# Will this change to a Trainium2 kernel pass its check?

The kernel runs 3 model parts in a row (gemma270, modernb, openelm) on the 8 cores of one Trainium2 chip. It is written with Tile and Bass and kept as a source tree under src/, which a build step joins into one file. The check builds it, runs it in the instruction-level simulator with the race detector on, and compares the outputs with a reference. The source before the change passes.

## The change

~~~diff
--- a/src/common/consts.py
+++ b/src/common/consts.py
@@ -39,7 +39,7 @@
     core.nc.gpsimd.dma_start(out=core.tile("where")[:], in_=tokens.own(core, table[:, :, :], core.pool_pid))
 def mine_load(core):
     table = core.nc.inline_tensor(np.repeat(np.eye(CORES, dtype=np.float32)[:, None, :], P, axis=1), name="mine")
-    return core.tile("mine"), [((slice(0, P),), tokens.own(core, table[:, :, :]))]
+    return core.tile("mine"), [((slice(0, P),), tokens.own(core, table[:, :, :], core.pool_pid))]
 def table_load(core):
     table = core.nc.inline_tensor(np.concatenate([rotation(), owners()], axis=1), name="tables")
     return core.tile("tables"), [((slice(0, P),), table[:, :])]
--- a/src/common/stream.py
+++ b/src/common/stream.py
@@ -8,6 +8,11 @@
         self.sems = [core.tc.alloc_semaphore(f"load{i}") for i in range(RING)]
         self.count = 0
         self.held = []
+    def aside(self, queue, name, tile, pieces):
+        sem = self.core.tc.alloc_semaphore(name)
+        with self.core.tc.tile_critical(name=name, done={(sem, 16 * len(pieces)): [tile]}):
+            for place, src in pieces:
+                queue.dma_start(out=tile[place], in_=src).then_inc(sem, 16)
     def into(self, tile, pieces):
         nc = self.core.nc
         pieces = [cut for place, src in pieces for cut in short_rows(tile[place], src)]
--- a/src/common/warm.py
+++ b/src/common/warm.py
@@ -5,14 +5,14 @@
 class Warm:
     def __init__(self, core):
         self.core = core
-        self.out = None
+        self.zeros = None
     def fill(self, last, ns):
-        core = self.core
-        zeros = core.tile("zeros")
-        if self.out is None:
-            self.out = core.arena.bank(BANK, [BANK_F32])
-            core.nc.vector.memset(zeros[:], 0.0)
-        for _ in range(round(ns / COLUMN_NS / BANK_F32)):
-            mm = core.nc.tensor.matmul(self.out[:, 0:BANK_F32], core.tile("ident")[:], zeros[:], start=True, stop=True)
+        core, n = self.core, round(ns / COLUMN_NS / BANK_F32)
+        if self.zeros is None:
+            self.zeros = core.tile("zeros")
+            core.nc.vector.memset(self.zeros[:], 0.0)
+        out = core.arena.bank(BANK, [BANK_F32]) if n else None
+        for _ in range(n):
+            mm = core.nc.tensor.matmul(out[:, 0:BANK_F32], core.tile("ident")[:], self.zeros[:], start=True, stop=True)
             after(core, mm, last)
 
--- a/src/gemma270/config.py
+++ b/src/gemma270/config.py
@@ -17,7 +17,7 @@
         self.score_banks, self.turn_banks, self.mix_bank = banks["scores"], banks["turn"], banks["mix"]
         self.out_bank, self.sum_bank, self.query_banks = banks["out"], banks["sums"], banks["queries"]
 A = Group("A", 0, 64, 4, scores=(4, 5), turn=(0, 1), mix=6, out=3, sums=3, queries=(6,))
-B = Group("B", 64, 96, 2, scores=(4, 5, 6), turn=(0, 1), mix=2, out=2, sums=1, queries=(6, 2))
+B = Group("B", 64, 96, 2, scores=(4, 5, 6, 7), turn=(0, 1), mix=2, out=2, sums=1, queries=(6, 2))
 GROUPS = (A, B)
 HIDDEN_BANKS = (0, 1)
 KEY_BANK, VALUE_BANK = 4, 5
--- a/src/gemma270/ffn.py
+++ b/src/gemma270/ffn.py
@@ -7,8 +7,8 @@
         self.core, self.i, self.g = core, i, g
         self.acc, self.sums = output_bank(core, g)
         self.last = self.product = None
-    def add(self):
-        add_normed(self.core, self.g, self.acc, self.sums, self.last, G_M2 + 5 * self.i, self.core.tile(f"g{self.i}.eps2{self.g.tag}"))
+    def add(self, warm=True):
+        add_normed(self.core, self.g, self.acc, self.sums, self.last, G_M2 + 5 * self.i, self.core.tile(f"g{self.i}.eps2{self.g.tag}"), warm)
     def down(self, f):
         core, s, n = self.core, f"g{self.i}.", self.g.size
         hid, w = core.tile(s + "hid" + self.g.tag), core.stream[f"{s}w_down{f // 4}"]
--- a/src/gemma270/project.py
+++ b/src/gemma270/project.py
@@ -8,13 +8,13 @@
     bank = core.arena.bank(g.out_bank, [DIM_TILES * n])
     own = g.sum_bank == g.out_bank
     return view(bank, DIM_TILES, n), bank[:, DIM_TILES * n : (DIM_TILES + 1) * n] if own else None
-def add_normed(core, g, ps, sums, last, first_gain, plus=None):
+def add_normed(core, g, ps, sums, last, first_gain, plus=None, warm=True):
     n, x, v = g.size, core.tile("g.x" + g.tag), core.nc.vector
     shape = [P, DIM_TILES, n]
     sums = core.arena.bank(g.sum_bank, [n])[:, 0:n] if sums is None else sums
-    core.warm.fill(last, 500)
+    core.warm.fill(last, 500 * warm)
     done = norms.column_sums(core, sums, norms.squares(core, ps, [DIM_TILES, n]), DIM_TILES)
-    core.warm.fill(done, 1500)
+    core.warm.fill(done, 1500 * warm)
     z = core.tmp("work_a", shape, F32)
     v.tensor_tensor(z[:], ps, core.gain_block(first_gain, DIM_TILES, n), ALU.mult)
     r = norms.rstd(core, sums, DIM, EPS, plus=plus)
--- a/src/modernb/load.py
+++ b/src/modernb/load.py
@@ -3,7 +3,7 @@
 from src.common.hw import ALU, BF16, NEG
 from src.modernb.config import TOKENS, WINDOW
 def loads(core):
-    own = lambda name: tokens.own(core, core.ins[f"modernb_{name}"].rearrange("(i r) f -> r i f", r=8))
+    own = lambda name: tokens.own(core, core.ins[f"modernb_{name}"].rearrange("(i r) f -> r i f", r=8), core.pool_pid)
     return core.tile("m.turn_raw"), [((slice(0, TOKENS), j), own(name)) for j, name in enumerate(("cos", "sin"))]
 def to_columns(core):
     turn, nc = core.tile("m.turn_rows"), core.nc
--- a/src/schedule.py
+++ b/src/schedule.py
@@ -37,20 +37,21 @@
     g_load.key_positions(core)
     m_load.key_positions(core)
     x, turn = g_load.loads(core)
-    gains = core.tile("gain_rows")
-    for place, src in consts.gain_pieces(0, g_config.early_gains(core.ins)):
-        core.nc.scalar.dma_start(out=gains[place], in_=src)
+    stream, nc = core.stream, core.nc
+    gains = core.tile("gain_rows"), core.tile("gain_rows2")
+    stream.aside(nc.scalar, "gains", gains[0], consts.gain_pieces(0, g_config.early_gains(core.ins)))
+    rows = g_config.late_gains(core.ins) + m_config.gain_rows(core.ins) + o_config.gain_rows(core.ins)
+    stream.aside(nc.scalar, "late_gains", gains[1], consts.gain_pieces(18, rows))
     consts.where(core)
+    for name, load in (("angles", m_load.loads(core)), ("tables", consts.table_load(core)), ("mine", consts.mine_load(core))):
+        stream.aside(nc.gpsimd, name, *load)
     weights = g_plan.weights(core.ins, 0)
-    core.stream.run([x, weights[0], turn, *weights[1:4], *late_loads(core)])
+    stream.run([x, weights[0], turn, *weights[1:4]])
     g_load.x_to_columns(core)
-    consts.gain_columns(core, gains, 0, 18)
+    consts.gain_columns(core, gains[0], 0, 18)
     root = 640.0**0.5
     scale_gains(core, [(g_config.G_A, 10, root, root), (g_config.G_KN, 4, 16.0, 0.0)])
     g_load.turns_to_columns(core)
-def late_loads(core):
-    rows = g_config.late_gains(core.ins) + m_config.gain_rows(core.ins) + o_config.gain_rows(core.ins)
-    return [(core.tile("gain_rows2"), consts.gain_pieces(18, rows)), m_load.loads(core), consts.table_load(core), consts.mine_load(core)]
 def late_gains(core):
     consts.gain_columns(core, core.tile("gain_rows2"), 18, 88)
     root = 640.0**0.5
@@ -66,7 +67,6 @@
     g_qkv.keys_values(core, 0, A, ex)
     sent, matmul = g_qkv.keys_values(core, 0, B, ex)
     ex.close()
-    core.stream.hold(core.tile("g0.keysB"), core.tile("g0.valsB"))
     core.stream.run([*g_plan.weights(core.ins, 0)[4:], *g_plan.weights(core.ins, 1), keys, *m_plan.weights(core.ins)])
     g_qkv.tables(core, 0, "q")
     with behind(core, matmul), as_written(core, "PE"):
@@ -83,12 +83,11 @@
 def first_layer(core):
     g_attend.attend(core, 0, A)
     g_project.project_out(core, 0, A)
-    ffn = Ffn(core, 0, A).run(0, 8)
+    ffn = Ffn(core, 0, A).run(0, 16)
     with behind(core, ffn.last):
         g_attend.attend(core, 0, B)
-    ffn.run(8, 16)
     g_project.project_out(core, 0, B)
-    ffn.add()
+    ffn.add(warm=False)
     core.ex = g_qkv.exchange(core, 1)
     g_qkv.tables(core, 1)
     g_qkv.keys_values(core, 1, A, core.ex)
@@ -105,7 +104,7 @@
     ffn = Ffn(core, 1, A).run(0, 16)
     with behind(core, ffn.last):
         g_attend.attend(core, 1, B)
-    ffn.add()
+    ffn.add(warm=False)
     g_output.finish(core, A)
     g_project.project_out(core, 1, B)
     ffn = Ffn(core, 1, B).run(0, 16)
@@ -125,8 +124,9 @@
     with behind(core, *last):
         for n in range(5):
             o_cache.key_columns(core, n)
+    core.stream.run(weights[:3])
     core.stream.hold(core.tile("m.keys"), core.tile("m.vals"))
-    core.stream.run([*o_plan.cache(core)[1:], *weights])
+    core.stream.run([*o_plan.cache(core)[1:], *weights[3:]])
     m_attend.attend(core)
     g_output.send(core, B, (0, 1))
     m_project.project_out(core)
~~~

## Review

The change moves loads to other queues, changes how the warm-up fill takes its bank tile, widens a bank list and reorders streams. In which order do loads and holds run in src/schedule.py?

~~~text
$ cat -n src/schedule.py | sed -n '1,80p'
1	from src.common import consts, core as core_module
2	from src.common.arena import Arena, Buf
3	from src.common.hw import BF16, F32
4	from src.common.order import as_written, behind
5	from src.common.stream import Stream
6	from src.gemma270 import attend as g_attend, config as g_config, load as g_load, output as g_output, plan as g_plan, project as g_project, qkv as g_qkv
7	from src.gemma270.config import A, B
8	from src.gemma270.ffn import Ffn
9	from src.modernb import attend as m_attend, config as m_config, ffn as m_ffn, load as m_load, output as m_output, plan as m_plan, project as m_project, qkv as m_qkv
10	from src.openelm import attend as o_attend, cache as o_cache, config as o_config, ffn as o_ffn, output as o_output, plan as o_plan, project as o_project, qkv as o_qkv
11	STAGES = ["load"] + g_plan.STAGES[:10] + ["late"] + g_plan.STAGES[10:]
12	STAGES += ["o.cache", "m.qkv", "m.att", "m.out", "m.ffn", "o.qkv", "o.att", "o.out", "o.ffn", "end"]
13	def buffers():
14	    shared = [
15	        Buf("tables", [132], F32, "load", "late"),
16	        Buf("gain_rows", [128], BF16, "load", "load", parts=18),
17	        Buf("gain_rows2", [128], BF16, "load", "late", parts=70),
18	        Buf("gains", [88], F32, "load", "end"),
19	        Buf("ident", [128], BF16, "load", "end"),
20	        Buf("ones", [128], BF16, "load", "end"),
21	        Buf("zeros", [512], BF16, "load", "end"),
22	        Buf("head_ones", [128], BF16, "load", "end"),
23	        Buf("turn", [128], BF16, "late", "end"),
24	        Buf("owner", [4], BF16, "late", "end"),
25	        Buf("mine", [8], F32, "load", "end"),
26	        Buf("where", [2], F32, "load", "late"),
27	        Buf("eps", [8], F32, "load", "end"),
28	    ]
29	    return shared + g_plan.buffers() + m_plan.buffers() + o_plan.buffers()
30	def scale_gains(core, parts):
31	    g = core.tile("gains")
32	    for first, count, scale, shift in parts:
33	        consts.affine(core, g[:, first : first + count], g[:, first : first + count], scale, shift)
34	def begin(core):
35	    core.act.want("Exp")
36	    consts.make(core)
37	    g_load.key_positions(core)
38	    m_load.key_positions(core)
39	    x, turn = g_load.loads(core)
40	    gains = core.tile("gain_rows")
41	    for place, src in consts.gain_pieces(0, g_config.early_gains(core.ins)):
42	        core.nc.scalar.dma_start(out=gains[place], in_=src)
43	    consts.where(core)
44	    weights = g_plan.weights(core.ins, 0)
45	    core.stream.run([x, weights[0], turn, *weights[1:4], *late_loads(core)])
46	    g_load.x_to_columns(core)
47	    consts.gain_columns(core, gains, 0, 18)
48	    root = 640.0**0.5
49	    scale_gains(core, [(g_config.G_A, 10, root, root), (g_config.G_KN, 4, 16.0, 0.0)])
50	    g_load.turns_to_columns(core)
51	def late_loads(core):
52	    rows = g_config.late_gains(core.ins) + m_config.gain_rows(core.ins) + o_config.gain_rows(core.ins)
53	    return [(core.tile("gain_rows2"), consts.gain_pieces(18, rows)), m_load.loads(core), consts.table_load(core), consts.mine_load(core)]
54	def late_gains(core):
55	    consts.gain_columns(core, core.tile("gain_rows2"), 18, 88)
56	    root = 640.0**0.5
57	    scale_gains(core, [(g_config.G_A2, 30, root, root), (m_config.G_A, 24, 768.0**0.5, 0.0), (o_config.G_M, 12, 1536.0**0.5, 0.0), (o_config.G_KN, 1, 8.0, 0.0)])
58	def late_tables(core):
59	    consts.unpack_tables(core)
60	    m_load.to_columns(core)
61	    m_load.mask(core)
62	def gemma(core):
63	    keys, _ = o_plan.cache(core)
64	    ex = g_qkv.exchange(core, 0)
65	    g_qkv.tables(core, 0, "k")
66	    g_qkv.keys_values(core, 0, A, ex)
67	    sent, matmul = g_qkv.keys_values(core, 0, B, ex)
68	    ex.close()
69	    core.stream.hold(core.tile("g0.keysB"), core.tile("g0.valsB"))
70	    core.stream.run([*g_plan.weights(core.ins, 0)[4:], *g_plan.weights(core.ins, 1), keys, *m_plan.weights(core.ins)])
71	    g_qkv.tables(core, 0, "q")
72	    with behind(core, matmul), as_written(core, "PE"):
73	        _, turned = g_qkv.queries(core, 0, A)
74	        last = g_qkv.queries(core, 0, B)
75	    with behind(core, turned, sent):
76	        g_load.mask(core)
77	    with behind(core, *last, sent):
78	        late_gains(core)
79	    first = first_layer(core)
80	    with behind(core, first.last, first.product):
~~~

The preceding lines of src/schedule.py showed the early load order but not the stream's mechanics. How do run, into, hold and the load semaphores in src/common/stream.py order a DMA against the tile's earlier and later users?

~~~text
$ cat -n src/common/stream.py | sed -n '1,70p'
1	from src.common.order import as_written
2	RING = 6
3	ROW = 512
4	class Stream:
5	    def __init__(self, core):
6	        self.core = core
7	        self.tiles = {}
8	        self.sems = [core.tc.alloc_semaphore(f"load{i}") for i in range(RING)]
9	        self.count = 0
10	        self.held = []
11	    def into(self, tile, pieces):
12	        nc = self.core.nc
13	        pieces = [cut for place, src in pieces for cut in short_rows(tile[place], src)]
14	        sem = self.sems[self.count % RING]
15	        self.count += 1
16	        with self.core.tc.tile_critical(name=f"load{self.count}", done={(sem, 16 * len(pieces)): [tile]}):
17	            if self.held:
18	                nc.sync.keepalive_nop([nc.sync.lower_ap(t[:]) for t in self.held])
19	                self.held = []
20	            for dst, src in pieces:
21	                nc.sync.dma_start(out=dst, in_=src).then_inc(sem, 16)
22	    def load(self, name, source, shape, parts=128):
23	        t = self.core.arena.chunk(name, shape, parts=parts)
24	        self.into(t, source if isinstance(source, list) else [((slice(0, parts),), source)])
25	        self.tiles[name] = t
26	    def run(self, loads):
27	        with as_written(self.core, "SP"):
28	            for x in loads:
29	                self.into(*x) if len(x) == 2 else self.load(*x)
30	    def hold(self, *tiles):
31	        self.held += tiles
32	    def __getitem__(self, name):
33	        return self.tiles[name]
34	def short_rows(dst, src):
35	    n = src.shape[-1]
36	    if n < 2 * ROW:
37	        return [(dst, src)]
38	    at = lambda t, c: t[(*[slice(None)] * (len(t.shape) - 1), slice(c, min(c + ROW, n)))]
39	    return [(at(dst, c), at(src, c)) for c in range(0, n, ROW)]
40	def rows_of(ap, tiles):
41	    return ap.rearrange("(k p) n -> p k n", k=tiles)
~~~

The lines of src/common/stream.py showed run under as_written "SP" with six ring semaphores, and a held list emitted as a keepalive before the next load; aside has neither. They also showed chunks taken from the arena at load time. How does src/common/arena.py place buffers and banks?

~~~text
$ cat -n src/common/arena.py | sed -n '1,80p'
1	from src.common.hw import BANK_BYTES, BANK_F32, BF16, F32, P, width
2	SBUF_BYTES = 207 * 1024
3	SCRATCH_BYTES = 29 * 1024
4	class Buf:
5	    def __init__(self, name, shape, dtype, first, last, parts=P):
6	        self.name, self.shape, self.dtype, self.first, self.last, self.parts = name, list(shape), dtype, first, last, parts
7	        size = width(dtype)
8	        for n in shape:
9	            size *= n
10	        self.bytes = -(-size // 32) * 32
11	        self.offset = None
12	def lay_out(bufs, stages):
13	    order = {s: i for i, s in enumerate(stages)}
14	    top, done = 0, []
15	    for b in sorted(bufs, key=lambda b: -b.bytes):
16	        lo, hi = order[b.first], order[b.last]
17	        assert lo <= hi, b.name
18	        near = sorted((d for d in done if order[d.first] <= hi and order[d.last] >= lo), key=lambda d: d.offset)
19	        at = 0
20	        for d in near:
21	            if at + b.bytes <= d.offset:
22	                break
23	            at = max(at, d.offset + d.bytes)
24	        b.offset = at
25	        done.append(b)
26	        top = max(top, at + b.bytes)
27	    return top
28	class Arena:
29	    def __init__(self, tc, stack, bufs, stages):
30	        self.bufs = {b.name: b for b in bufs}
31	        assert len(self.bufs) == len(bufs)
32	        self.fixed = lay_out(bufs, stages)
33	        self.ring_bytes = (SBUF_BYTES - SCRATCH_BYTES - self.fixed) // 64 * 64
34	        print("bytes: fixed", self.fixed, "ring", self.ring_bytes)
35	        assert self.ring_bytes > 0
36	        self.sbuf = stack.enter_context(tc.sbuf_pool(name="arena", bufs=1))
37	        self.psum = stack.enter_context(tc.psum_pool(name="banks", bufs=1))
38	        self.at = 0
39	        self.count = 0
40	        self.tiles = {}
41	    def tile(self, name):
42	        if name not in self.tiles:
43	            b = self.bufs[name]
44	            self.tiles[name] = self.sbuf.tile([b.parts, *b.shape], b.dtype, name=f"a_{b.name}", tag=f"a_{b.name}", offset=b.offset)
45	        return self.tiles[name]
46	    def chunk(self, name, shape, dtype=BF16, parts=P):
47	        size = width(dtype)
48	        for n in shape:
49	            size *= n
50	        size = -(-size // 64) * 64
51	        if self.at + size > self.ring_bytes:
52	            self.at = 0
53	        at, self.at = self.at, self.at + size
54	        return self.sbuf.tile([parts, *shape], dtype, name=f"w_{name}", tag=f"w_{name}", offset=self.fixed + at)
55	    def bank(self, first, shape, dtype=F32, parts=P):
56	        size = width(dtype)
57	        for n in shape:
58	            size *= n
59	        banks = -(-size // BANK_BYTES)
60	        assert first + banks <= 8
61	        self.count += 1
62	        whole = self.psum.tile([P, banks * BANK_F32 * 4 // width(dtype)], dtype, name=f"b{first}_{self.count}", tag=f"b{first}_{self.count}", offset=first * BANK_BYTES)
63	        return whole
64	def view(tile, *dims, parts=P, start=0):
65	    n = 1
66	    for d in dims:
67	        n *= d
68	    flat = tile[0:parts, start : start + n]
69	    if len(dims) == 1:
70	        return flat
71	    names = "abcd"[: len(dims)]
72	    return flat.rearrange(f"p ({' '.join(names)}) -> p {' '.join(names)}", **dict(zip(names, dims)))
~~~

The arena lines showed that a bank call always makes a new tile at first * BANK_BYTES. The hazard named here is bank 7, which the B score list now takes. Where over src/ are banks taken, and what is the number BANK in src/common/warm.py?

~~~text
$ grep -rnE '\.bank\(|BANK ?=|BANKS? ?=|_BANK|_bank|warm\.' src
src/modernb/norm.py:8:    sums = core.arena.bank(banks[0], [TOKENS])[:, 0:TOKENS]
src/modernb/norm.py:12:    sums = core.arena.bank(banks[1], [TOKENS])[:, 0:TOKENS]
src/modernb/output.py:7:    ps = view(core.arena.bank(6, [768], BF16), DIM_TILES, 128)
src/modernb/project.py:8:    ps = view(core.arena.bank(0, [384]), DIM_TILES, TOKENS)
src/modernb/ffn.py:9:        ps = view(core.arena.bank(3 + f % 4, [2 * TOKENS]), 2, TOKENS)
src/modernb/ffn.py:15:    ps = view(core.arena.bank(0, [384]), DIM_TILES, TOKENS)
src/modernb/attend.py:8:    ps = core.arena.bank(a % 3, [512])
src/modernb/attend.py:15:    ps = view(core.arena.bank(3 + a % 2, [512], BF16), KEY_TILES, P)
src/modernb/attend.py:21:    ps = core.arena.bank(5 + a % 2, [P])
src/modernb/load.py:11:    ps = view(core.arena.bank(3, [2 * TOKENS], BF16), 2, TOKENS)
src/modernb/qkv.py:16:    ps = view(core.arena.bank(bank, [384]), DIM_TILES, TOKENS)
src/modernb/qkv.py:24:    ps2 = view(core.arena.bank(bank + 1, [384]), DIM_TILES, TOKENS)
src/modernb/qkv.py:41:        ps = core.arena.bank(2, [1024])
src/common/warm.py:3:BANK = 7
src/common/warm.py:13:            self.out = core.arena.bank(BANK, [BANK_F32])
src/common/consts.py:59:    ps = core.arena.bank(6, [n], BF16)
src/common/norms.py:25:    core.warm.fill(last, gap)
src/gemma270/config.py:17:        self.score_banks, self.turn_banks, self.mix_bank = banks["scores"], banks["turn"], banks["mix"]
src/gemma270/config.py:18:        self.out_bank, self.sum_bank, self.query_banks = banks["out"], banks["sums"], banks["queries"]
src/gemma270/config.py:22:HIDDEN_BANKS = (0, 1)
src/gemma270/config.py:23:KEY_BANK, VALUE_BANK = 4, 5
src/gemma270/output.py:12:        ps = view(core.arena.bank(banks[s], [640], BF16), DIM_TILES, 128)
src/gemma270/project.py:6:def output_bank(core, g):
src/gemma270/project.py:8:    bank = core.arena.bank(g.out_bank, [DIM_TILES * n])
src/gemma270/project.py:9:    own = g.sum_bank == g.out_bank
src/gemma270/project.py:14:    sums = core.arena.bank(g.sum_bank, [n])[:, 0:n] if sums is None else sums
src/gemma270/project.py:15:    core.warm.fill(last, 500)
src/gemma270/project.py:17:    core.warm.fill(done, 1500)
src/gemma270/project.py:26:    ps, sums = output_bank(core, g)
src/gemma270/project.py:32:    sums = core.arena.bank(g.sum_bank, [n])[:, 0:n]
src/gemma270/ffn.py:3:from src.gemma270.config import DIM_TILES, G_M2, HIDDEN_BANKS, HIDDEN_TILES
src/gemma270/ffn.py:4:from src.gemma270.project import add_normed, output_bank
src/gemma270/ffn.py:8:        self.acc, self.sums = output_bank(core, g)
src/gemma270/ffn.py:22:            ps = core.arena.bank(HIDDEN_BANKS[t // step % 2], [step * 2 * n])[:, 0 : step * 2 * n].rearrange("p (f j n) -> p f j n", f=step, j=2)
src/gemma270/attend.py:21:        ps = core.arena.bank(g.score_banks[core.scores % len(g.score_banks)], [size])
src/gemma270/attend.py:35:        ps = view(core.arena.bank(g.turn_banks[core.turns % 2], [512], BF16), 4, P)
src/gemma270/attend.py:41:    ps = view(core.arena.bank(g.mix_bank, [256]), 2, P)
src/gemma270/load.py:14:        got = view(core.arena.bank(half, [480], BF16), 2 * len(tiles), 80)
src/gemma270/load.py:25:        got = view(core.arena.bank(2 + j, [160], BF16), 2, 80)
src/gemma270/qkv.py:7:from src.gemma270.config import DIM, DIM_TILES, EPS, G_A, G_KN, G_QN, GROUPS, HEAD, KEY_BANK, VALUE_BANK
(62 lines in all)
~~~

The grep gave BANK = 7 in src/common/warm.py and norms.py line 25 as a caller of fill. How does src/gemma270/attend.py use score_banks for group B, and does any other fill of the warm bank sit between the allocation and last read of a score tile?

~~~text
$ cat -n src/gemma270/attend.py | sed -n '1,80p'
1	from src.common import softmax
2	from src.common.arena import view
3	from src.common.hw import BF16, P
4	from src.common.matmul import chain
5	from src.gemma270.config import A, B
6	from src.gemma270.qkv import row_scales
7	BANK_KEYS = 512
8	def key_tile(j):
9	    return (A, j) if j < A.key_tiles else (B, j - A.key_tiles)
10	def scores(core, i, g, b):
11	    s = f"g{i}."
12	    q = core.tile(s + "q" + g.tag)[:, :, b - g.first_block]
13	    n = 256 * (b + 1)
14	    out = []
15	    for first in range(0, n, BANK_KEYS):
16	        size = min(BANK_KEYS, n - first)
17	        masked = first + size == n
18	        owner, j = key_tile(first // P)
19	        keys = core.tile(s + "keys" + owner.tag)
20	        pick = lambda e: keys[:, :, e, 16 * j : 16 * j + size // 8].rearrange("p r (j i) -> p j r i", i=16)
21	        ps = core.arena.bank(g.score_banks[core.scores % len(g.score_banks)], [size])
22	        core.scores += 1
23	        for e in range(2):
24	            core.nc.tensor.matmul(ps[:, 0:size], q[:, e].rearrange("p h q -> p (h q)"), pick(e), start=e == 0, stop=e == 1 and not masked)
25	        if masked:
26	            core.nc.tensor.matmul(ps[:, size - 256 : size], core.tile("ident")[:], core.tile("g.mask")[:], start=False, stop=True)
27	        out.append(ps[:, 0:size])
28	    return out
29	def mix(core, i, g, b, p):
30	    nc, s = core.nc, f"g{i}."
31	    tiles = 2 * (b + 1)
32	    pt = core.tmp("turned", [P, 10, P], BF16)
33	    for first in range(0, tiles, 4):
34	        size = min(4, tiles - first)
35	        ps = view(core.arena.bank(g.turn_banks[core.turns % 2], [512], BF16), 4, P)
36	        for j in range(size):
37	            nc.tensor.transpose(ps[:, j, :], p[:, (first + j) * P : (first + j + 1) * P], core.tile("ident")[:])
38	        copy = nc.vector.tensor_copy if core.turns % 2 else nc.scalar.copy
39	        copy(pt[:, first : first + size, :], ps[:, 0:size, :])
40	        core.turns += 1
41	    ps = view(core.arena.bank(g.mix_bank, [256]), 2, P)
42	    for e in range(2):
43	        pairs = []
44	        for j in range(tiles):
45	            owner, t = key_tile(j)
46	            pairs.append((core.tile(s + "vals" + owner.tag)[:, t, e * P : (e + 1) * P], pt[:, j, :]))
47	        chain(core, ps[:, e, :], pairs)
48	    first = 32 * (b - g.first_block)
49	    out = core.tile(s + "mix" + g.tag)[:, :, :, first : first + 32]
50	    copy = nc.vector.tensor_copy if b % 2 else nc.scalar.copy
51	    copy(out, ps.rearrange("p e (h q) -> p e h q", h=4))
52	def attend(core, i, g):
53	    row_scales(core, i, g)
54	    core.turns = core.scores = 0
55	    waiting = None
56	    rq = core.tile(f"g{i}.rq{g.tag}")
57	    for b in range(g.first_block, g.first_block + g.blocks):
58	        parts = scores(core, i, g, b)
59	        p = core.tmp("probs", [P, 1280], BF16)
60	        outs = [p[:, BANK_KEYS * c : BANK_KEYS * c + x.shape[1]] for c, x in enumerate(parts)]
61	        inv = softmax.exponentials(core, outs, parts, rq[:, b - g.first_block : b - g.first_block + 1])
62	        softmax.normalize(core, outs, inv)
63	        if waiting:
64	            mix(core, i, g, *waiting)
65	        waiting = (b, p)
66	    mix(core, i, g, *waiting)
~~~

attend.py line 21 takes a new tile per score chunk. What do the documentation pages say on tile_critical with done counts, on tile release, and on semaphores shared by several loads?

~~~text
$ grep -rnE 'tile_critical|done=|semaphore race|offset=|issue_after|manual_schedule|released?' docs
(library or docs, not printed)
~~~

The schedule lines showed gain rows, where, tables and mine all coming from src/common/consts.py. Which processor register, if any, does each load use?

~~~text
$ cat -n src/common/consts.py | sed -n '1,80p'
1	import numpy as np
2	from src.common import arena as ar
3	from src.common import tokens
4	from src.common.hw import ALU, BF16, CORES, F32, P
5	def rotation():
6	    r = np.zeros((P, P), np.float32)
7	    for m in range(P):
8	        if m % 64 < 32:
9	            r[m + 32, m] = -1.0
10	        else:
11	            r[m - 32, m] = 1.0
12	    return r
13	def owners():
14	    s = np.zeros((P, 4), np.float32)
15	    for row in range(36):
16	        s[row, row % 12 // 4] = 1.0
17	    return s
18	def row_positions():
19	    t = np.zeros((CORES, P, 2), np.float32)
20	    for r in range(CORES):
21	        for p in range(P):
22	            q = p % 32
23	            t[r, p, 0] = 16 * (q // 2) + 2 * r + q % 2
24	            t[r, p, 1] = 8 * (p % 64) + r
25	    return t
26	def make(core):
27	    nc = core.nc
28	    ident = core.tile("ident")
29	    nc.gpsimd.memset(ident[:], 1.0)
30	    nc.gpsimd.affine_select(ident[:], ident[:], [[-1, P]], ALU.is_equal, 0.0, base=0, channel_multiplier=1)
31	    nc.vector.memset(core.tile("ones")[:], 1.0)
32	    heads = core.tile("head_ones")
33	    nc.vector.memset(heads[:], 0.0)
34	    for half in range(2):
35	        cut = slice(64 * half, 64 * half + 64)
36	        nc.vector.memset(heads[cut, cut], 1.0)
37	def where(core):
38	    table = core.nc.inline_tensor(row_positions(), name="row_positions")
39	    core.nc.gpsimd.dma_start(out=core.tile("where")[:], in_=tokens.own(core, table[:, :, :], core.pool_pid))
40	def mine_load(core):
41	    table = core.nc.inline_tensor(np.repeat(np.eye(CORES, dtype=np.float32)[:, None, :], P, axis=1), name="mine")
42	    return core.tile("mine"), [((slice(0, P),), tokens.own(core, table[:, :, :]))]
43	def table_load(core):
44	    table = core.nc.inline_tensor(np.concatenate([rotation(), owners()], axis=1), name="tables")
45	    return core.tile("tables"), [((slice(0, P),), table[:, :])]
46	def unpack_tables(core):
47	    raw = core.tile("tables")
48	    core.nc.vector.tensor_copy(core.tile("turn")[:], raw[:, 0:P])
49	    core.nc.vector.tensor_copy(core.tile("owner")[:], raw[:, P : P + 4])
50	def gain_pieces(first, rows):
51	    pieces = []
52	    for ap, row, count, copies in rows:
53	        span = P // copies
54	        for c in range(copies):
55	            pieces.append(((slice(row - first, row - first + count), slice(c * span, (c + 1) * span)), ap))
56	    return pieces
57	def gain_columns(core, rows, first, last):
58	    n = last - first
59	    ps = core.arena.bank(6, [n], BF16)
60	    core.nc.tensor.transpose(ps[:, 0:n], rows[0:n], core.tile("ident")[0:n, 0:n])
61	    core.nc.vector.tensor_copy(core.tile("gains")[:, first:last], ps[:, 0:n])
62	def affine(core, out, src, scale, shift):
63	    core.nc.vector.tensor_scalar(out, src, scale, shift, ALU.mult, ALU.add)
~~~

The docs grep pointed to docs/trainium-docs/programming-models/02-tile.md lines 118 to 182 on critical sections with done counts; consts.py showed mine and where using a rank-dependent source. What orders a section with done counts against earlier users, and when do counts of shared semaphores mix?

~~~text
$ cat -n docs/trainium-docs/programming-models/02-tile.md | sed -n '116,194p'
(library or docs, not printed)
~~~

02-tile.md line 171 leaves to the kernel, among other cases, a DMA on the GpSimd queue that is still running when the remote-DMA descriptor rings are next reset. The loads angles, tables and mine are now on that queue. The docs grep pointed to 02-tile.md lines 48 to 61 on tiles placed by offset. What does Tile do when a new tile overlaps an older one whose readers are traced later, the case of ring chunks and banks?

~~~text
$ cat -n docs/trainium-docs/programming-models/02-tile.md | sed -n '46,68p'
(library or docs, not printed)
~~~

02-tile.md said counts of a listed semaphore start from the entry, an increment waits for the previous section's count, and the first write of a tile placed by offset waits for the last use of those that were written before on the same bytes. The stream lines left the purpose of the removed hold on g0.keysB and g0.valsB open. Stage windows decide which fixed Buf entries share SBUF bytes once layer zero is reordered. What are the stages, Buf entries and weight shapes in src/gemma270/plan.py?

~~~text
$ cat -n src/gemma270/plan.py | sed -n '1,80p'
1	from src.common.arena import Buf
2	from src.common.hw import BF16, F32, I32
3	from src.common.stream import rows_of
4	from src.gemma270.config import A, DIM_TILES, GROUPS, HIDDEN_TILES, LAYERS, TOKENS
5	STAGES = ["g0.preA", "g0.preB", "g0.attA", "g0.outA", "g0.ffnA", "g0.attB", "g0.outB", "g0.postA", "g1.preA", "g0.ffnB"]
6	STAGES += ["g1.attA", "g1.preB", "g1.outA", "g1.ffnA", "g1.attB", "g1.postA", "g1.outB", "g1.ffnB", "g1.postB"]
7	def buffers():
8	    n = TOKENS
9	    b = [
10	        Buf("g.x_rows", [2, 640], BF16, "load", "load", parts=80),
11	        Buf("g.turn_rows", [2, 2, 128], BF16, "load", "load", parts=80),
12	        Buf("g.cos", [n], F32, "load", "g1.preA"),
13	        Buf("g.sin", [n], F32, "load", "g1.preA"),
14	        Buf("g.key_pos", [256], I32, "load", "g0.preB"),
15	        Buf("g.mask", [256], BF16, "g0.preB", "g1.attB"),
16	        Buf("g.y", [DIM_TILES, n], BF16, "g1.postA", "m.out"),
17	    ]
18	    for g in GROUPS:
19	        b.append(Buf("g.x" + g.tag, [DIM_TILES, g.size], F32, "load", "g1.post" + g.tag))
20	        b.append(Buf("g.y_rows" + g.tag, [2, 640], BF16, "g1.postA", "m.out", parts=g.size // 2))
21	    for i in range(LAYERS):
22	        for kind in ("qc", "qs", "kc", "ks"):
23	            b.append(Buf(f"g{i}.{kind}", [2, n], F32, f"g{i}.preA" if i == 0 else "g0.ffnA", f"g{i}.preB"))
24	        for g in GROUPS:
25	            s, t, m = f"g{i}.", g.tag, g.size
26	            early = "load" if i == 0 else "g0.ffnA"
27	            end = "attB" if g is A else "ffnB"
28	            b += [
29	                Buf(s + "h" + t, [DIM_TILES, m], BF16, s + "pre" + t, s + "pre" + ("B" if i == 0 else t)),
30	                Buf(s + "k" + t, [2, m], BF16, s + "pre" + t, s + "att" + t),
31	                Buf(s + "v" + t, [256], BF16, s + "pre" + t, s + "att" + t, parts=m),
32	                Buf(s + "q" + t, [2, g.blocks, 4, 32], BF16, s + "pre" + t, s + "att" + t),
33	                Buf(s + "qsq" + t, [2, g.blocks, 4, 32], BF16, s + "pre" + t, s + "att" + t),
34	                Buf(s + "rq" + t, [g.blocks], F32, s + "att" + t, s + "att" + t),
35	                Buf(s + "keys" + t, [8, 2, m], BF16, early, s + "attB"),
36	                Buf(s + "vals" + t, [g.key_tiles, 256], BF16, early, s + "attB"),
37	                Buf(s + "mix" + t, [2, 4, m], BF16, s + "att" + t, s + "out" + t),
38	                Buf(s + "h2" + t, [DIM_TILES, m], BF16, s + "out" + t, s + end),
39	                Buf(s + "r2" + t, [m], F32, s + "out" + t, s + end),
40	                Buf(s + "eps2" + t, [m], F32, s + "out" + t, f"g{i}.postA" if g is A else "g1.postB" if i else "g1.preB"),
41	                Buf(s + "hid" + t, [HIDDEN_TILES, m], BF16, s + "ffn" + t, s + end),
42	            ]
43	    return b
44	def weights(ins, i):
45	    w = lambda name: ins[f"gemma270_{name}"][i]
46	    s = f"g{i}."
47	    loads = [
48	        (s + "w_k", rows_of(w("w_k"), 5), [5, 256]),
49	        (s + "w_v", rows_of(w("w_v"), 5), [5, 256]),
50	        (s + "w_q", rows_of(w("w_q"), 5), [5, 1024]),
51	        (s + "w_o", rows_of(w("w_o"), 8), [8, 640]),
52	    ]
53	    for c in range(4):
54	        cols = slice(512 * c, 512 * c + 512)
55	        loads.append((f"{s}w_gate{c}", rows_of(w("w_gate")[:, cols], 5), [5, 512]))
56	        loads.append((f"{s}w_up{c}", rows_of(w("w_up")[:, cols], 5), [5, 512]))
57	        loads.append((f"{s}w_down{c}", rows_of(w("w_down")[cols, :], 4), [4, 640]))
58	    return loads
~~~

The change keeps Ffn.run and, in src/schedule.py, calls its second half ahead of attention for B. How does src/gemma270/ffn.py use its hidden tiles, its hidden banks and its accumulator across run calls?

~~~text
$ cat -n src/gemma270/ffn.py | sed -n '1,50p'
1	from src.common.hw import ACT, ALU, BF16, F32, P
2	from src.common.matmul import cols, project
3	from src.gemma270.config import DIM_TILES, G_M2, HIDDEN_BANKS, HIDDEN_TILES
4	from src.gemma270.project import add_normed, output_bank
5	class Ffn:
6	    def __init__(self, core, i, g):
7	        self.core, self.i, self.g = core, i, g
8	        self.acc, self.sums = output_bank(core, g)
9	        self.last = self.product = None
10	    def add(self):
11	        add_normed(self.core, self.g, self.acc, self.sums, self.last, G_M2 + 5 * self.i, self.core.tile(f"g{self.i}.eps2{self.g.tag}"))
12	    def down(self, f):
13	        core, s, n = self.core, f"g{self.i}.", self.g.size
14	        hid, w = core.tile(s + "hid" + self.g.tag), core.stream[f"{s}w_down{f // 4}"]
15	        for o in range(DIM_TILES):
16	            start, stop = f == 0 and o == 0, f == HIDDEN_TILES - 1
17	            self.last = core.nc.tensor.matmul(self.acc[:, o, :], w[:, f % 4, cols(o)], hid[:, f, :], start=start, stop=stop, skip_group_check=True)
18	    def run(self, first, last):
19	        core, s, n, step = self.core, f"g{self.i}.", self.g.size, self.g.hidden_step
20	        h, hid, r = (core.tile(s + t + self.g.tag) for t in ("h2", "hid", "r2"))
21	        for t in range(first, last, step):
22	            ps = core.arena.bank(HIDDEN_BANKS[t // step % 2], [step * 2 * n])[:, 0 : step * 2 * n].rearrange("p (f j n) -> p f j n", f=step, j=2)
23	            for f in range(step):
24	                c, at = (t + f) // 4, cols((t + f) % 4)
25	                project(core, ps[:, f, 0, :], core.stream[f"{s}w_gate{c}"], at, h, DIM_TILES)
26	                project(core, ps[:, f, 1, :], core.stream[f"{s}w_up{c}"], at, h, DIM_TILES)
27	            a = core.tmp("act", [P, step, n], BF16)
28	            gate = core.tmp("gate", [P, step, n], F32)
29	            core.nc.vector.tensor_tensor(gate[:], ps[:, :, 0, :], r[:].unsqueeze(1).to_broadcast([P, step, n]), ALU.mult)
30	            core.act(a[:], gate[:], ACT.Gelu_apprx_tanh)
31	            self.product = core.nc.vector.tensor_tensor(hid[:, t : t + step, :], a[:], ps[:, :, 1, :], ALU.mult)
32	            for f in range(t - step, t):
33	                if f >= 0:
34	                    self.down(f)
35	        if last == HIDDEN_TILES:
36	            for f in range(HIDDEN_TILES - step, HIDDEN_TILES):
37	                self.down(f)
38	        return self
~~~

Softmax is the code that reads score banks between their allocation and the next use. Which engines read the score tiles in src/common/softmax.py, and does it take a bank or fill of its own?

~~~text
$ cat -n src/common/softmax.py | sed -n '1,40p'
1	from src.common.hw import ACT, ALU, AX, F32, P
2	def row_shift(core, parts, scale):
3	    nc, rows, n = core.nc, parts[0].shape[0], len(parts)
4	    tops = core.tmp("tops", [P, 4], F32, 3)
5	    for c, x in enumerate(parts):
6	        nc.vector.tensor_reduce(tops[0:rows, c : c + 1], x, AX.X, ALU.max, negate=True)
7	    top, last = tops[0:rows, 0:1], tops[0:rows, n - 1 : n]
8	    if n == 3:
9	        nc.vector.tensor_tensor(top, top, tops[0:rows, 1:2], ALU.min)
10	    if n == 1 and scale is None:
11	        return top
12	    shift = core.tmp("shift", [P, 1], F32, 3)[0:rows]
13	    if scale is None:
14	        nc.vector.tensor_tensor(shift, top, last, ALU.min)
15	    elif n == 1:
16	        nc.vector.tensor_tensor(shift, top, scale, ALU.mult)
17	    else:
18	        nc.vector.scalar_tensor_tensor(shift, top, last, scale, ALU.min, ALU.mult)
19	    return shift
20	def exponentials(core, outs, parts, scale=None):
21	    nc, rows, n = core.nc, parts[0].shape[0], len(parts)
22	    shift = row_shift(core, parts, scale)
23	    totals = core.tmp("totals", [P, 4], F32, 3)
24	    inv = core.tmp("inv", [P, 1], F32, 3)
25	    for c, (out, x) in enumerate(zip(outs, parts)):
26	        core.act(out, x, ACT.Exp, bias=shift, scale=1.0 if scale is None else scale, accum_out=totals[0:rows, c : c + 1])
27	    total = totals[0:rows, 0:1]
28	    if n > 1:
29	        total = totals[0:rows, 3:4]
30	        nc.vector.tensor_reduce(total, totals[0:rows, 0:n], AX.X, ALU.add)
31	    nc.vector.reciprocal(inv[0:rows], total)
32	    return inv
33	def normalize(core, outs, inv):
34	    for out in outs:
35	        core.nc.vector.tensor_scalar(out, out, inv[0 : out.shape[0], 0:1], None, ALU.mult)
~~~

softmax.py takes no bank and no fill. What a ring reset does to a GpSimd DMA in flight was not shown, so that hazard stays open. Ring size was not computed. Does the changed kernel pass the check?

## Verdict

1. Bank 7: B scores now share it with fills. arena.py line 62 makes a new tile per call, and the changed fill takes one in each call with matmuls instead of keeping an old one. attend.py and softmax.py make no fill between score writes and reads, and each fill takes a new tile, so Tile's reuse wait orders both directions.
2. Layer zero: FFN A's run(0, 16) is now traced before attention B, which is placed behind ffn.last; its add still follows project_out for B. Its accumulator stays in bank 3; B uses banks 4 to 7, 0, 1, mix and output 2, sums 1. hidA, h2A and r2A last through g0.attB in plan.py.
3. Asides: each has its own semaphore and a done count of 16 per piece; stream.into had six shared ones. Tile adds the readers' waits. The moved sources of angles and mine use pool_pid, as where did on GpSimd; that of tables takes no rank. gain_rows, gain_rows2, tables and mine begin at stage load.
4. Removed hold: its keepalive_nop on SP named keysB and valsB ahead of the next load (stream.py line 18). Chunks lie above arena.fixed, keysB and valsB below it.
5. o.w_q, o.w_k and o.w_v before the hold: a chunk's first write waits for the last use of older chunks on the same bytes; exact ring offsets were not computed.
6. Open: a section's DMA on the GpSimd queue that still runs when the remote-DMA rings are next reset (02-tile.md line 171). Nothing read shows harm; likely landed by then. This risk weighs most. Likely outcome: it passes.

Forecast: passes.

## The check

~~~text
tile_stack_gemma270_modernb_openelm.py: 43 modules, 1447 lines
Relative error of output 0 in the simulator: 5.274e-03
Relative error of output 1 in the simulator: 6.055e-03
Relative error of output 2 in the simulator: 6.589e-03
1 passed
~~~

## What the pass rests on

The check passed with relative errors between 5.274e-03 and 6.589e-03; it does not show why. The choice with most weight is the new bank tile that each fill with matmuls takes on bank 7. Which exact lines of src/common/warm.py now make that tile, and what orders each fill matmul?

~~~text
$ cat -n src/common/warm.py | sed -n '1,20p'
1	from src.common.hw import BANK_F32
2	from src.common.order import after
3	BANK = 7
4	COLUMN_NS = 0.5
5	class Warm:
6	    def __init__(self, core):
7	        self.core = core
8	        self.zeros = None
9	    def fill(self, last, ns):
10	        core, n = self.core, round(ns / COLUMN_NS / BANK_F32)
11	        if self.zeros is None:
12	            self.zeros = core.tile("zeros")
13	            core.nc.vector.memset(self.zeros[:], 0.0)
14	        out = core.arena.bank(BANK, [BANK_F32]) if n else None
15	        for _ in range(n):
16	            mm = core.nc.tensor.matmul(out[:, 0:BANK_F32], core.tile("ident")[:], self.zeros[:], start=True, stop=True)
17	            after(core, mm, last)
~~~

A persistent warm tile would be written again after the scores of group B have taken bank 7. Which matmul does the fill in src/gemma270/project.py follow after attention B, and does that matmul depend on the attention result?

~~~text
$ cat -n src/gemma270/project.py | sed -n '1,45p'
1	from src.common import norms
2	from src.common.arena import view
3	from src.common.hw import ALU, F32, P
4	from src.common.matmul import chain, cols
5	from src.gemma270.config import DIM, DIM_TILES, EPS, G_A2, G_M
6	def output_bank(core, g):
7	    n = g.size
8	    bank = core.arena.bank(g.out_bank, [DIM_TILES * n])
9	    own = g.sum_bank == g.out_bank
10	    return view(bank, DIM_TILES, n), bank[:, DIM_TILES * n : (DIM_TILES + 1) * n] if own else None
11	def add_normed(core, g, ps, sums, last, first_gain, plus=None, warm=True):
12	    n, x, v = g.size, core.tile("g.x" + g.tag), core.nc.vector
13	    shape = [P, DIM_TILES, n]
14	    sums = core.arena.bank(g.sum_bank, [n])[:, 0:n] if sums is None else sums
15	    core.warm.fill(last, 500 * warm)
16	    done = norms.column_sums(core, sums, norms.squares(core, ps, [DIM_TILES, n]), DIM_TILES)
17	    core.warm.fill(done, 1500 * warm)
18	    z = core.tmp("work_a", shape, F32)
19	    v.tensor_tensor(z[:], ps, core.gain_block(first_gain, DIM_TILES, n), ALU.mult)
20	    r = norms.rstd(core, sums, DIM, EPS, plus=plus)
21	    v.tensor_tensor(z[:], z[:], r[:].unsqueeze(1).to_broadcast(shape), ALU.mult)
22	    v.tensor_tensor(x[:], x[:], z[:], ALU.add)
23	def project_out(core, i, g):
24	    s, n = f"g{i}.", g.size
25	    m, w = core.tile(s + "mix" + g.tag), core.stream[s + "w_o"]
26	    ps, sums = output_bank(core, g)
27	    for o in range(DIM_TILES):
28	        last = chain(core, ps[:, o, :], [(w[:, 2 * a + e, cols(o)], m[:, e, a, :]) for a in range(4) for e in range(2)])
29	    add_normed(core, g, ps, sums, last, G_A2 + 5 * i)
30	    x, h, r, plus = (core.tile(t + g.tag) for t in ("g.x", s + "h2", s + "r2", s + "eps2"))
31	    core.nc.vector.tensor_tensor(h[:], x[:], core.gain_block(G_M + 5 * i, DIM_TILES, n), ALU.mult)
32	    sums = core.arena.bank(g.sum_bank, [n])[:, 0:n]
33	    norms.column_sums(core, sums, norms.squares(core, x[:], [DIM_TILES, n]), DIM_TILES)
34	    norms.rstd(core, sums, DIM, EPS, out=r)
35	    core.nc.vector.tensor_scalar(plus[:], sums, DIM * EPS, (DIM * EPS) ** 2, ALU.mult, ALU.add)
~~~

warm.py line 14 takes a new tile on bank 7 in each fill with matmuls, and line 17 puts those matmuls after last. In project.py lines 25 to 29 last is a chain over the mix tile that attention writes, so it does depend on the result. Does one tile kept across fills still let the kernel build?

A new bank 7 tile in each fill (warm.py line 14) lets the old tile end before a score tile of group B takes the bank. With one kept tile, the fill of project_out(core, 0, B) writes the old tile after attention B. The score's first write then waits for the old tile's last use, and that fill is placed after a chain reading the mix tile, which attention writes from those scores. The cycle should make Tile's scheduler refuse the build, with a wait for a tile slot.

~~~diff
--- a/src/common/warm.py
+++ b/src/common/warm.py
@@ -11,7 +11,9 @@
         if self.zeros is None:
             self.zeros = core.tile("zeros")
             core.nc.vector.memset(self.zeros[:], 0.0)
-        out = core.arena.bank(BANK, [BANK_F32]) if n else None
+        if n and not hasattr(self, "out"):
+            self.out = core.arena.bank(BANK, [BANK_F32])
+        out = self.out if n else None
         for _ in range(n):
             mm = core.nc.tensor.matmul(out[:, 0:BANK_F32], core.tile("ident")[:], self.zeros[:], start=True, stop=True)
             after(core, mm, last)
~~~

Deadlock at the build: Tile's scheduler likely reports a deadlock on a tile slot in bank 7, with a score tile of group B waiting for the kept warm tile. The simulator should never start.

~~~text
tile_stack_gemma270_modernb_openelm.py: 43 modules, 1449 lines
E   concourse.bass_interp.DeadlockException: Deadlock detected!
E   Tile w_g1.w_up2_505 (needed by I-5176, InstRemoteWaitInc from src/common/stream.py:21) is waiting for a slot of tag 'w_g1.w_up2' (without tag= or offset=, a tile's tag is its name) of pool 'arena' (bufs=1); live tiles on the bytes of that tag's free slots: w_g0.w_o_198.
E   Tile b7_37_1158 (needed by I-1159, InstMatmult from src/gemma270/attend.py:24) is waiting for a slot of tag 'b7_37' (without tag= or offset=, a tile's tag is its name) of pool 'banks' (bufs=1); live tiles on the bytes of that tag's free slots: b7_7_272.
E   Tile b6_43_1208 (needed by I-1209, InstMatmult from src/gemma270/attend.py:24) is waiting for a slot of tag 'b6_43' (without tag= or offset=, a tile's tag is its name) of pool 'banks' (bufs=1); live tiles on the bytes of that tag's free slots: b6_36_1155.
E   If tiles on the same bytes must be live at the same time, give one of them other bytes, for example with offset= or a larger ring window.
Core 0 deadlocked waiting for tile slot w_g1.w_up2_505 (space=SB, bytes=655360, tag=Some("w_g1.w_up2_arena_95")) in I-5176
Core 0 deadlocked waiting for tile slot b7_37_1158 (space=PSUM, bytes=262144, tag=Some("b7_37_banks_98")) in I-1159
Core 0 deadlocked waiting for tile slot b6_43_1208 (space=PSUM, bytes=262144, tag=Some("b6_43_banks_98")) in I-1209
(cores stuck: [0]; every core's waits and its program are in check.log)
1 failed
~~~

## Why

In src/common/warm.py, each fill with matmuls takes a new tile on bank 7, and group B's score tiles, now on banks 4 to 7, take that bank in turn. With one tile kept across fills, Tile's scheduler refused the build: score tile b7_37, needed by the matmul at src/gemma270/attend.py:24, waited while b7_7 was live on its bytes. A fill in project_out(core, 0, B) writes the kept tile after a chain reading the mix tile that attention computes from those scores, which closes the cycle. The runs do not isolate the side-queue loads, the removed hold, the feed-forward reorder or the OpenELM load order. A warm tile kept across fills held while group B's scores stayed off bank 7 and failed once they used it, whereas a new tile per fill held with them there.

Read before the verdict: src/schedule.py:1-80, src/common/stream.py:1-70, src/common/arena.py:1-80, src/gemma270/attend.py:1-80, src/common/consts.py:1-80, docs/trainium-docs/programming-models/02-tile.md:116-194, docs/trainium-docs/programming-models/02-tile.md:46-68, src/gemma270/plan.py:1-80, src/gemma270/ffn.py:1-50, src/common/softmax.py:1-40.
